# Will this change to a Trainium2 kernel pass its check?

The kernel runs 3 model parts in a row (loftr, wavlm, wan) on the 8 cores of one Trainium2 chip. It is written with Tile and Bass and kept as a source tree under src/, which a build step joins into one file. The check builds it, runs it in the instruction-level simulator with the race detector on, and compares the outputs with a reference. The source before the change passes.

## The change

~~~diff
--- a/src/loftr/front.py
+++ b/src/loftr/front.py
@@ -16,7 +16,7 @@
     s.at["percore"] = s.load(k["percore"][:, :], ins["percore"][bass.ds(me * 128, 128), :], k["percore"])
     for name in ("k", "v", "q"):
         s.tiles(("l", name), t["l_w" + name], ins["loftr_w_" + name])
-        if name == "q":
+        if name == "k":
             s.at["table"] = s.load(k["table"][:, :], ins["table"][:, 128:], k["table"])
     for lane, vectors in ((s.rows, (("g_a", 0), ("b_a", 6))), (s.small, (("g_m", 12), ("b_m", 18)))):
         for name, row in vectors:
--- a/src/schedule.py
+++ b/src/schedule.py
@@ -74,9 +74,6 @@
     wan.spread(h, k, n)
     wan.fold(h, n, range(0, 3))
     wan.keep_warm(h, k, 14)
-    x.after(w["w_xg1"][:, :, :, :])
-    x.gather((n["n_kv2g"][:, :, :, :, :].rearrange("p r t a c -> p r (t a c)"), flat3(n["n_kvs2"][:, :, :, :].rearrange("p t a c -> p t (a c)"))),
-             stream="quiet")
     with s.block(h, "stream_mod", gate=w["w_xg1"]):
         wan_loads.mod_columns(h, s, n, ins, 1)
     wavlm.feed_forward(h, k, w)
@@ -92,10 +89,7 @@
     x.gather((flat(n["n_ng"]), flat3(n["n_wn"])))
     wan.modulation(h, k, n, 1)
     x.gather((n["n_modg1"][:, :].rearrange("p (r c) -> p r c", r=8), n["n_msend1"][:, :]))
-    wan.normal_keys(h, k, n)
-    x.settle("quiet")
-    wan.turn_keys(h, k, n)
-    wan.keep_warm(h, k, 4)
+    wan.keep_warm(h, k, 8)
     with s.block(h, "stream_cq1", gate=n["n_ng"]):
         wan_loads.square(s, n, ins, "cq", range(1, 3))
         wan_loads.square(s, n, ins, "o", range(0, 2))
@@ -107,6 +101,9 @@
         wan_loads.square(s, n, ins, "o", range(2, 4))
     wan.self_attention(h, k, n)
     x.scatter((flat(n["n_recv"]), flat(n["n_send"])))
+    x.gather((n["n_kv2g"][:, :, :, :, :].rearrange("p r t a c -> p r (t a c)"), flat3(n["n_kvs2"][:, :, :, :].rearrange("p t a c -> p t (a c)"))),
+             stream="quiet")
+    x.settle("quiet")
     wan.keep_warm(h, k, 14)
     wan.spread_rest(h, n)
     wan.zeros(h, n)
--- a/src/wan/crosskv.py
+++ b/src/wan/crosskv.py
@@ -47,10 +47,11 @@
     dve.wait(act, norms.rsqrt(h, t["n_r2"][:, :], t["n_r2"][:, :], 1.0 / D, EPS))
     for tt in range(2):
         ins = nc.vector.tensor_scalar(_rows(t, tt), _rows(t, tt), t["n_r2"][:, tt : tt + 1], None, ALU.mult)
-    dve.up(ins)
-def turn_keys(h, k, t, banks):
+    return dve.up(ins)
+def turn_keys(h, k, t, banks, normed):
     nc, pe, act, dve = h.nc, h.pe, h.act, h.dve
     vecs = k["vecs2"]
+    pe.wait(dve, normed)
     act.wait(dve, dve.up(nc.vector.tensor_tensor(t["n_gg"][:, :], vecs[:, G_CQ : G_CQ + 12], vecs[:, G_CK : G_CK + 12], ALU.mult)))
     dve.wait(dve, dve.n)
     for b, bank in enumerate(banks):
--- a/src/wan/layer.py
+++ b/src/wan/layer.py
@@ -25,17 +25,6 @@
         h.pe.holds(*_names(t, "mem", "memT"), k["ident"], *h.bank[0:3])
         h.act.holds(t["n_memT"], h.bank[1])
         h.dve.holds(t["n_memT"], h.bank[0], h.bank[2])
-def normal_keys(h, k, t):
-    with h.section("wan_normal_keys"):
-        crosskv.normal_keys(h, k, t)
-        h.act.holds(*_names(t, "kv2g", "junk", "r2"))
-        h.dve.holds(*_names(t, "kv2g", "r2"))
-def turn_keys(h, k, t):
-    with h.section("wan_turn_keys"):
-        crosskv.turn_keys(h, k, t, h.bank[0:3])
-        h.pe.holds(t["n_kv2g"], k["ident"], *h.bank[0:3])
-        h.act.holds(*_names(t, "gg", "k2T"), h.bank[1])
-        h.dve.holds(*_names(t, "gg", "k2T"), k["vecs2"], h.bank[0], h.bank[2])
 def spread(h, k, t):
     with h.section("wan_spread"):
         mod.slot_bias(h, k, t, h.bank[5], mod.spread(h, t, 0))
@@ -94,15 +83,17 @@
 def token_stages(h, k, t, w):
     with h.section("wan_tokens"):
         x2b = tokens.output(h, k, t, w["w_y"][:, :, :])
-        q = tokens.queries(h, k, t, x2b)
-        cmix = tokens.cross(h, k, t, q)
+        normed = crosskv.normal_keys(h, k, t)
+        tokens.queries(h, k, t, x2b)
+        crosskv.turn_keys(h, k, t, [h.bank[i] for i in (3, 4, 2)], normed)
+        cmix = tokens.cross(h, k, t)
         x3b = tokens.cross_output(h, k, t, cmix)
         tokens.second_norm(h, k, t, x3b)
         h.table(GELU)
         h.pe.holds(*_names(t, "mixB", "bias", "x2b", "sq", "q2p", "k2T", "p2", "pT2", "kv2g", "cmix", "wco0", "wco1", "wco2", "wco3", "x3b"))
         h.pe.holds(k["pick64"], k["ones"], k["ident"], *h.bank)
-        h.act.holds(*_names(t, "x2", "x2b", "sq", "rs", "p2", "neg", "tot", "pT2", "cmix", "x3", "x3b", "c", "n", "mods"), *h.bank)
-        h.dve.holds(*_names(t, "mixB", "x2", "mods", "q2p", "rs", "neg", "tot", "p2", "pT2", "cmix", "x3", "c", "n"), w["w_y"], *h.bank)
+        h.act.holds(*_names(t, "x2", "x2b", "sq", "rs", "p2", "neg", "tot", "pT2", "cmix", "x3", "x3b", "c", "n", "mods", "kv2g", "junk", "r2", "gg", "k2T"), *h.bank)
+        h.dve.holds(*_names(t, "mixB", "x2", "mods", "q2p", "rs", "neg", "tot", "p2", "pT2", "cmix", "x3", "c", "n", "kv2g", "gg", "r2", "k2T"), w["w_y"], k["vecs2"], *h.bank)
 def feed_forward(h, k, t):
     with h.section("wan_ffn"):
         bias = k["vecs2"][:, B_UP : B_UP + 5]
--- a/src/wan/tokens.py
+++ b/src/wan/tokens.py
@@ -56,7 +56,6 @@
             kk = 6 * b + i
             ins = nc.tensor.matmul(total, lhsT=k["ones"][:, :], rhs=t["n_sq"][:, kk, :], start=kk == 0, stop=kk == KT - 1)
     act.wait(pe, pe.up(ins))
-    filler(h, k, h.bank[3])(4)
     scale = norms.rsqrt(h, t["n_rs"][:, :], total, 1.0 / D, EPS, factor=math.log(SCALE))
     dve.wait(act, scale)
     rs = t["n_rs"][:, :].unsqueeze(1).unsqueeze(1).to_broadcast([128, 3, 2, N])
@@ -64,10 +63,11 @@
         out = t["n_q2p"][:, 3 * b : 3 * b + 3, 0:4:3, :]
         ins = nc.vector.tensor_tensor(out, bank[:, 0:384].rearrange("p (a e n) -> p a e n", e=2, n=N), rs, ALU.mult)
     return dve.up(ins)
-def cross(h, k, t, q):
+def cross(h, k, t):
     have = []
     nc, pe, act, dve = h.nc, h.pe, h.act, h.dve
-    pe.wait(dve, q)
+    pe.wait(dve, dve.n)
+    pe.wait(act, act.n)
     def score(pair, out):
         for hh in range(2):
             ins = nc.tensor.matmul(
~~~

## Review

The diff moves the quiet gather of n_kv2g in src/schedule.py behind self_attention and the scatter, and moves normal_keys and turn_keys into token_stages. This look asks what order of sections, gathers, settles and stream blocks surrounds the old and new places of that gather.

~~~text
$ cat -n src/schedule.py | sed -n '55,134p'
55	    loftr.closing(h, k, l, n)
56	    loftr.feed_forward(h, k, l)
57	    wavlm.project(h, s, k, w, l["l_y"], l["l_y"][:, :, 0:NA])
58	    window(x, w)
59	    loftr.rows_out(h, k, l)
60	    wan.keep_warm(h, k, 16)
61	    with s.block(h, "stream_raw", gate=w["w_vn"], small=[s.late]):
62	        wavlm_loads.loads(s, w, ins, ("o",))
63	        wan_loads.mod_columns(h, s, n, ins, 0)
64	        wavlm_loads.ffn_loads(s, w, ins)
65	        wan_loads.slot_columns(h, s, n, ins)
66	        wan_loads.late_small(h, s.late, nc.sync, n, ins)
67	    wavlm.attention(h, k, w)
68	    wavlm.vector_table(h, k, w)
69	    wan.cond(h, k, n)
70	    wan.modulation(h, k, n, 0)
71	    x.gather((n["n_modg0"][:, :].rearrange("p (r c) -> p r c", r=8), n["n_msend0"][:, :]))
72	    wavlm.close_attention(h, k, w, l["l_y"], l["l_y"][:, :, 0:NA])
73	    x.gather(*((flat(w[f"w_xg{c}"]), flat3(w[f"w_nb{c}"])) for c in range(2)))
74	    wan.spread(h, k, n)
75	    wan.fold(h, n, range(0, 3))
76	    wan.keep_warm(h, k, 14)
77	    x.after(w["w_xg1"][:, :, :, :])
78	    x.gather((n["n_kv2g"][:, :, :, :, :].rearrange("p r t a c -> p r (t a c)"), flat3(n["n_kvs2"][:, :, :, :].rearrange("p t a c -> p t (a c)"))),
79	             stream="quiet")
80	    with s.block(h, "stream_mod", gate=w["w_xg1"]):
81	        wan_loads.mod_columns(h, s, n, ins, 1)
82	    wavlm.feed_forward(h, k, w)
83	    x.scatter(*((flat(w[f"w_parts{c}"]), flat(w[f"w_part{c}"])) for c in range(2)))
84	    wan.rope_tables(h, k, n)
85	    wan.fold(h, n, range(3, 6))
86	    wan.keep_warm(h, k, 8)
87	    with s.block(h, "stream_cq3", gate=w["w_parts1"]):
88	        wan_loads.square(s, n, ins, "cq", range(3, 4))
89	        wan_loads.square(s, n, ins, "cq", range(0, 1))
90	    wavlm.finish(h, k, w)
91	    wan.input_norm(h, k, n, w)
92	    x.gather((flat(n["n_ng"]), flat3(n["n_wn"])))
93	    wan.modulation(h, k, n, 1)
94	    x.gather((n["n_modg1"][:, :].rearrange("p (r c) -> p r c", r=8), n["n_msend1"][:, :]))
95	    wan.normal_keys(h, k, n)
96	    x.settle("quiet")
97	    wan.turn_keys(h, k, n)
98	    wan.keep_warm(h, k, 4)
99	    with s.block(h, "stream_cq1", gate=n["n_ng"]):
100	        wan_loads.square(s, n, ins, "cq", range(1, 3))
101	        wan_loads.square(s, n, ins, "o", range(0, 2))
102	    wan.queries_keys(h, k, n)
103	    x.gather((n["n_sg"][:, :], n["n_srow"][:, :]), pattern="R p f -> S (R p) f")
104	    wan.values_rope(h, k, n)
105	    wan.keep_warm(h, k, 6, bank=5)
106	    with s.block(h, "stream_co", gate=n["n_sg"]):
107	        wan_loads.square(s, n, ins, "o", range(2, 4))
108	    wan.self_attention(h, k, n)
109	    x.scatter((flat(n["n_recv"]), flat(n["n_send"])))
110	    wan.keep_warm(h, k, 14)
111	    wan.spread_rest(h, n)
112	    wan.zeros(h, n)
113	    wavlm.rows_out(h, k, w)
114	    with s.block(h, "stream_last", gate=n["n_recv"]):
115	        wan_loads.square(s, n, ins, "co", range(0, 4))
116	    wan.token_stages(h, k, n, w)
117	    with s.block(h, "stream_ffn", small=[s.bias]):
118	        wan_loads.feed_forward(s, n, ins)
119	        for rows in (y0, y1):
120	            rows.clear(s.bias, nc.sync, n["n_zero"])
121	    x.gather(*((flat(n[f"n_hg{c}"]), flat3(n[f"n_h3{c}"])) for c in range(4)))
122	    x.after(n["n_hg3"][:, :, :, :])
123	    y0.send(x, l["l_ynat"])
124	    y1.send(x, w["w_ynat"])
125	    gate = nc.sync.keepalive_nop([nc.sync.lower_ap(n["n_hg3"][:, :, :, :])])
126	    with tc.issue_after(gate.ins):
127	        y0.store(nc.sync, outs[0][0 : 8 * NA, :], 0, NA)
128	        y0.store(nc.sync, outs[0][8 * NA :, :], NA, NB)
129	        y1.store(nc.sync, outs[1][:, :])
130	    wan.keep_warm(h, k, 12)
131	    x.settle_all()
132	    wan.feed_forward(h, k, n)
133	    x.scatter(*((flat(n[f"n_parts{c}"]), flat(n[f"n_part{c}"])) for c in range(4)))
134	    wan.finish(h, k, n)
~~~

src/schedule.py 77-97 held the quiet gather behind w_xg1 and settled it before turn_keys; the change puts gather and settle after line 109, ahead of stream_last and token_stages. Hazards: n_kvs2 overlapping other tiles in its longer life, n_kv2g overlapping other tiles at its new place, lost waits, counts reached early. From the imported wan package in the diff: where does the layout in src/wan/plan.py place these tiles and their neighbours?

~~~text
$ cat -n src/wan/plan.py | sed -n '1,80p'
1	from src.common.arena import BF16, F32
2	ROWS = [
3	    ("n_wmod0", [128, 12, 384], BF16, "W1", 36864),
4	    ("n_wmod1", [128, 12, 768], BF16, "W1", 46080),
5	    *((f"n_wo{q}", [128, 3, 1536], BF16, "W1", 9216 * q) for q in range(4)),
6	    *((f"n_wcq{q}", [128, 3, 1536], BF16, "W1", 36864 + 9216 * q) for q in range(4)),
7	    *((f"n_wco{q}", [128, 3, 1536], BF16, "W2", 9216 * q) for q in range(4)),
8	    ("n_wup", [128, 12, 560], BF16, "W1", 0),
9	    ("n_wdown", [112, 5, 1536], BF16, "W1", 13440),
10	    *((f"n_hg{c}", [128, 8, 3, 64], BF16, "W1", 36864 + 3072 * c) for c in range(4)),
11	    *((f"n_part{c}", [128, 8, 3, 64], BF16, "W1", 49152 + 3072 * c) for c in range(4)),
12	    *((f"n_parts{c}", [128, 8, 3, 64], BF16, "W1", 61440 + 3072 * c) for c in range(4)),
13	    ("n_raw", [128, 12, 3, 256], BF16, "W1", 0),
14	    ("n_wckv", [128, 12, 384], BF16, "WM", 18432),
15	    ("n_wf", [128, 6, 6, 128], BF16, "WF", 0),
16	    ("n_mem", [128, 2, 1536], BF16, "W2", 36864),
17	    ("n_memT", [128, 12, 256], BF16, "W2", 27648),
18	    ("n_junk", [128, 1536], BF16, "AC", 33472),
19	    ("n_junk32", [128, 2, 3, 128], F32, "W2", 30720),
20	    ("n_kvs2", [128, 2, 2, 192], BF16, "WM", 12288),
21	    ("n_kv2g", [128, 8, 2, 2, 192], BF16, "WM", 0),
22	    ("n_k2T", [128, 12, 256], BF16, "WM", 12288),
23	    ("n_modg0", [128, 24], F32, "CK", 15456),
24	    ("n_modg1", [128, 48], F32, "CK", 15552),
25	    ("n_mods", [128, 72], F32, "CK", 15744),
26	    ("n_sc", [128, 12], BF16, "CK", 16032),
27	    ("n_mod0", [128, 12], BF16, "CK", 16064),
28	    ("n_bslot", [128, 8], F32, "CK", 16096),
29	    ("n_btmp", [128, 6], F32, "CK", 16320),
30	    ("n_msend0", [128, 3], F32, "CK", 16160),
31	    ("n_msend1", [128, 6], F32, "CK", 16192),
32	    ("n_gg", [128, 12], F32, "CK", 16224),
33	    ("n_r2", [128, 2], F32, "CK", 16288),
34	    ("n_bias", [12, 4, 128], BF16, "CK", 7264),
35	    ("n_bckv", [1, 384], BF16, "CK", 5152),
36	    ("n_wn", [128, 6, 64], BF16, "AC", 29888),
37	    ("n_ng", [128, 8, 6, 64], BF16, "W2", 18432),
38	    ("n_csn", [128, 12, 64], BF16, "W1", 64512),
39	    ("n_dup", [128, 12, 128], BF16, "W2", 24576),
40	    ("n_cs", [128, 2, 768], BF16, "WM", 24576),
41	    ("n_kq", [128, 1792], BF16, "AC", 0),
42	    ("n_rot", [128, 1792], BF16, "AC", 3584),
43	    ("n_sqr", [128, 2, 512], BF16, "AC", 7168),
44	    ("n_t1", [128, 2, 512], BF16, "AC", 9216),
45	    ("n_t2", [128, 2, 512], BF16, "AC", 33472),
46	    ("n_rk", [128, 512], F32, "AC", 11264),
47	    ("n_p", [128, 3, 512], BF16, "AC", 13312),
48	    ("n_v", [128, 4, 256], BF16, "AC", 16384),
49	    ("n_pT", [128, 4, 768], BF16, "WM", 18432),
50	    ("n_srow", [1, 1024], BF16, "AC", 25280),
51	    ("n_sg", [8, 1024], BF16, "AC", 31424),
52	    ("n_neg", [128, 6], F32, "AC", 23296),
53	    ("n_tot", [128, 6], F32, "AC", 23328),
54	    ("n_rq", [128, 6], F32, "AC", 23360),
55	    ("n_send", [128, 8, 2, 64], BF16, "AC", 18432),
56	    ("n_recv", [128, 8, 2, 64], BF16, "AC", 20480),
57	    ("n_mixB", [128, 4, 64], BF16, "AC", 22784),
58	    ("n_x2", [128, 12, 64], F32, "W2", 36864),
59	    ("n_x2b", [128, 12, 64], BF16, "W2", 39936),
60	    ("n_x3", [128, 12, 64], F32, "W2", 41472),
61	    ("n_x3b", [128, 12, 64], BF16, "W2", 44544),
62	    ("n_q2p", [128, 6, 4, 64], BF16, "AC", 0),
63	    ("n_p2", [128, 6, 256], BF16, "AC", 3072),
64	    ("n_pT2", [128, 12, 128], BF16, "AC", 6144),
65	    ("n_cmix", [128, 12, 64], BF16, "AC", 9216),
66	    ("n_c", [128, 12, 64], F32, "AC", 10752),
67	    ("n_sq", [128, 12, 64], BF16, "AC", 13824),
68	    ("n_n", [128, 12, 64], BF16, "AC", 15360),
69	    *((f"n_h3{c}", [128, 3, 64], BF16, "AC", 16896 + 384 * c) for c in range(4)),
70	    ("n_rs", [128, 64], F32, "AC", 22528),
71	    ("n_hid", [112, 5, 512], BF16, "WM", 18432),
72	    ("n_y", [128, 12, 64], BF16, "AC", 0),
73	    ("n_zero", [128, 768], BF16, "AC", 33472),
74	    ("n_ynat0", [64, 768], BF16, "AC", 3072),
75	    ("n_ynat1", [64, 768], BF16, "AC", 4608),
76	    ("n_yall0", [64, 8, 768], BF16, "WM", 0),
77	    ("n_yall1", [64, 8, 768], BF16, "AC", 6144),
78	]
~~~

src/wan/plan.py puts n_junk at AC 33472 with 3072 bytes (1536 BF16, line 18) and n_zero at the same AC 33472 (line 73); schedule.py writes zeros at 112 and clears with n_zero at 120, while normal_keys now runs between. Where are n_zero and n_junk written, read and made live, and who turns ROWS into memory?

~~~text
$ grep -rnE 'n_zero|n_junk"|"junk"|"zero"|def zeros|ROWS|arena' src
src/wan/config.py:6:UP_ROWS, UP_TILES = 112, 5
src/wan/config.py:9:ROWS_USED = 87
src/wan/layer.py:5:from src.wan.config import B_UP, KA, KB, KT, QA, QB, UP_ROWS, UP_TILES
src/wan/layer.py:31:        h.act.holds(*_names(t, "kv2g", "junk", "r2"))
src/wan/layer.py:89:def zeros(h, t):
src/wan/layer.py:90:    with h.section("wan_zeros"):
src/wan/layer.py:91:        h.nc.gpsimd.memset(t["n_zero"][:, :], 0.0)
src/wan/layer.py:93:        h.pool.holds(t["n_q2p"], t["n_zero"])
src/wan/layer.py:110:        have = ffn.up(h, x=x, w=t["n_wup"], bias=bias, hid=t["n_hid"], tiles=UP_TILES, rows=UP_ROWS, banks=h.bank)
src/wan/layer.py:117:        ffn.down(h, hid=t["n_hid"], w=t["n_wdown"], part=part, tiles=UP_TILES, rows=UP_ROWS, banks=h.bank, have=have, reuse=UP_TILES)
src/wan/crosskv.py:45:        junk = t["n_junk"][:, :].rearrange("p (r c) -> p r c", r=8)
src/wan/plan.py:1:from src.common.arena import BF16, F32
src/wan/plan.py:2:ROWS = [
src/wan/plan.py:18:    ("n_junk", [128, 1536], BF16, "AC", 33472),
src/wan/plan.py:73:    ("n_zero", [128, 768], BF16, "AC", 33472),
src/wavlm/layer.py:3:from src.wan.config import ROWS_USED
src/wavlm/layer.py:16:        vectors.turn(h, k["vecs2"], k["rows2"], 0, ROWS_USED, k["ident"], h.bank[7])
src/wavlm/layer.py:19:def zeros(h, k, t):
src/wavlm/plan.py:1:from src.common.arena import BF16, F32
src/wavlm/plan.py:2:ROWS = [
src/schedule.py:2:from src.common.arena import Arena, BF16
src/schedule.py:3:from src.common.exchange import ROWS, Exchange
src/schedule.py:24:    arena = Arena(nc)
src/schedule.py:29:    k = arena.plan(consts.ROWS)
src/schedule.py:30:    l, w, n = arena.plan(loftr_plan.ROWS), arena.plan(wavlm_plan.ROWS), arena.plan(wan_plan.ROWS)
src/schedule.py:41:    x.scatter((l["l_got"][:, :], l["l_send"][:, :]), pattern=ROWS)
src/schedule.py:46:    x.scatter((l["l_pab"][:, :], l["l_pre"][:, :]), pattern=ROWS)
src/schedule.py:120:            rows.clear(s.bias, nc.sync, n["n_zero"])
src/common/arena.py:15:        self.fence = nc.alloc_sbuf_tensor("arena", [128, TOTAL], mybir.dt.uint8, align_bytes=32)
src/common/consts.py:3:from src.common.arena import BF16, F32
src/common/consts.py:8:ROWS = [
src/common/exchange.py:6:GATHER, SCATTER, ROWS = "R p f -> S p R f", "R p S f -> S p R f", "R (S p) f -> S (R p) f"
src/loftr/plan.py:1:from src.common.arena import BF16, F32
src/loftr/plan.py:2:ROWS = [
src/build.py:3:The modules import each other as usual, by full path: "from src.common.arena import place", "from src.common import arena".
~~~

The layout lines of src/wan/plan.py name src/common/arena as the import in line 1. This look asks how a placed tile becomes live there, and what happens to a tile when another tile over the same bytes is taken.

~~~text
$ cat -n src/common/arena.py | sed -n '1,80p'
1	from concourse import mybir
2	BF16, F32 = mybir.dt.bfloat16, mybir.dt.float32
3	SIZES = dict(W1=73728, W2=46080, WM=27648, WF=9216, CK=16384, AC=38912)
4	def region_starts():
5	    at, out = 0, {}
6	    for name, size in SIZES.items():
7	        out[name] = at
8	        at += size
9	    return out, at
10	STARTS, TOTAL = region_starts()
11	class Arena:
12	    def __init__(self, nc):
13	        self.nc = nc
14	        self.base = -(-nc.sbuf_base // 32) * 32
15	        self.fence = nc.alloc_sbuf_tensor("arena", [128, TOTAL], mybir.dt.uint8, align_bytes=32)
16	        self.placed = {}
17	    def place(self, name, shape, dtype, region, offset=0):
18	        size = mybir.dt.size(dtype)
19	        for n in shape[1:]:
20	            size *= n
21	        assert offset % 32 == 0 and offset + size <= SIZES[region], (name, offset, size, region)
22	        t = self.nc.alloc_sbuf_tensor_at(name, list(shape), dtype, offset=self.base + STARTS[region] + offset)
23	        self.placed[name] = t
24	        return t
25	    def plan(self, rows):
26	        return {name: self.place(name, shape, dtype, region, offset) for name, shape, dtype, region, offset in rows}
~~~

src/common/arena.py lines 17-24 place tensors at fixed byte offsets, so n_junk and n_zero share AC 33472 in the same arena; the layer writes n_zero with a gpsimd memset. From that grep, src/wan/crosskv.py line 45 uses n_junk: which engine writes it, how many bytes, and what waits stand before it?

~~~text
$ cat -n src/wan/crosskv.py | sed -n '28,80p'
28	            ins = nc.tensor.matmul(out, lhsT=t["n_memT"][:, kk, tt * 128 : tt * 128 + 128], rhs=t["n_wckv"][:, kk, :], start=False, stop=kk == 11)
29	        counts.append(pe.up(ins))
30	    return counts
31	def store(h, t, banks, counts):
32	    nc, act, dve = h.nc, h.act, h.dve
33	    for tt, bank in enumerate(banks):
34	        lane, copy = (act, nc.scalar.copy) if tt else (dve, nc.vector.tensor_copy)
35	        lane.wait(h.pe, counts[tt])
36	        lane.holds(t["n_kvs2"], at=lane.up(copy(t["n_kvs2"][:, tt, :, :], bank[:, 0:384].rearrange("p (a c) -> p a c", a=2))))
37	def pieces(head):
38	    core, at = divmod(head * 128, 192)
39	    return [(core, at, 128, 0)] if at <= 64 else [(core, at, 64, 0), (core + 1, 0, 64, 64)]
40	def _rows(t, tt):
41	    return t["n_kv2g"][:, :, tt, 0, :]
42	def normal_keys(h, k, t):
43	    nc, act, dve = h.nc, h.act, h.dve
44	    for tt in range(2):
45	        junk = t["n_junk"][:, :].rearrange("p (r c) -> p r c", r=8)
46	        act.then(nc.scalar.activation(junk, _rows(t, tt), ACT.Square, accum_out=t["n_r2"][:, tt : tt + 1]))
47	    dve.wait(act, norms.rsqrt(h, t["n_r2"][:, :], t["n_r2"][:, :], 1.0 / D, EPS))
48	    for tt in range(2):
49	        ins = nc.vector.tensor_scalar(_rows(t, tt), _rows(t, tt), t["n_r2"][:, tt : tt + 1], None, ALU.mult)
50	    dve.up(ins)
51	def turn_keys(h, k, t, banks):
52	    nc, pe, act, dve = h.nc, h.pe, h.act, h.dve
53	    vecs = k["vecs2"]
54	    act.wait(dve, dve.up(nc.vector.tensor_tensor(t["n_gg"][:, :], vecs[:, G_CQ : G_CQ + 12], vecs[:, G_CK : G_CK + 12], ALU.mult)))
55	    dve.wait(dve, dve.n)
56	    for b, bank in enumerate(banks):
57	        view = bank[:, :].bitcast(BF16)
58	        for i in range(4):
59	            head = b * 4 + i
60	            for tt in range(2):
61	                for core, c, width, row in pieces(head):
62	                    out = view[row : row + width, i * 256 + tt * 128 : i * 256 + tt * 128 + 128]
63	                    ins = nc.tensor.transpose(out, _rows(t, tt)[:, core, c : c + width], k["ident"][:, :])
64	        turned = pe.up(ins)
65	        lane = act if b % 2 else dve
66	        lane.wait(pe, turned)
67	        for i in range(4):
68	            head = b * 4 + i
69	            out, src, g = t["n_k2T"][:, head, :], view[:, i * 256 : i * 256 + 256], t["n_gg"][:, head : head + 1]
70	            if lane is act:
71	                ins = nc.scalar.activation(out, src, ACT.Copy, scale=g)
72	            else:
73	                ins = nc.vector.tensor_scalar(out, src, g, None, ALU.mult)
74	        lane.up(ins)
~~~

The schedule lines 119-120 call clear on y0 and y1 with s.bias, nc.sync and n_zero behind token_stages. This look asks where clear, send and holds are defined, so that the reader of n_zero and what orders it can be opened.

~~~text
$ grep -rnE 'def (clear|holds|block|section|settle|settle_all|after|gather|_send|send|store|wait|up|keep_warm|_names)\b|class ' src
src/wan/layer.py:6:def _names(t, *ns):
src/wan/layer.py:18:def keep_warm(h, k, count, bank=7):
src/wan/crosskv.py:31:def store(h, t, banks, counts):
src/wan/loads.py:8:    def up(dst, src):
src/wavlm/layer.py:6:def _names(t, *names):
src/wavlm/qkv.py:19:    def up(dst, src):
src/common/arena.py:11:class Arena:
src/common/stream.py:4:class Stream:
src/common/stream.py:11:    def block(self, h, name, gate=None, small=()):
src/common/lanes.py:3:class Lane:
src/common/lanes.py:6:    def up(self, ins, by=1):
src/common/lanes.py:13:    def wait(self, lane, count):
src/common/lanes.py:16:    def holds(self, *tensors, at=None):
src/common/lanes.py:18:class Hands:
src/common/lanes.py:37:    def section(self, name, extra=()):
src/common/root.py:1:class Rows:
src/common/root.py:5:    def clear(self, lane, engine, zero):
src/common/root.py:10:    def send(self, x, src):
src/common/root.py:12:    def store(self, engine, out, first=0, rows=None):
src/common/ffn.py:4:def up(h, *, x, w, bias, hid, tiles, rows, banks):
src/common/exchange.py:7:class Exchange:
src/common/exchange.py:10:    def settle_all(self):
src/common/exchange.py:13:    def settle(self, stream):
src/common/exchange.py:43:    def gather(self, *pairs, pattern=GATHER, stream=None):
src/common/exchange.py:47:    def after(self, arrived):
src/loftr/layer.py:6:def _names(t, *names):
src/loftr/front.py:65:    def wait(tile, kk):
src/build.py:43:class Module:
src/build.py:112:            self.edit(n.lineno, line.index(n.name.encode(), line.index(b"class " if isinstance(n, ast.ClassDef) else b"def ", n.col_offset) + 4), n.name, self.prefix + n.name)
~~~

src/wan/crosskv.py line 46 has the activation write all 1536 columns of n_junk with squares, and normal_keys issues no wait before that loop. The grep pointed to src/common/root.py line 5 for clear: which memory does clear read through its zero argument, and to what output bytes does it copy?

~~~text
$ cat -n src/common/root.py | sed -n '1,30p'
1	class Rows:
2	    def __init__(self, nc, name, rows, dtype):
3	        self.nc, self.rows = nc, rows
4	        self.all = nc.dram_tensor(name, [8, rows, 768], dtype)
5	    def clear(self, lane, engine, zero):
6	        dst = self.all[:, :, :].rearrange("r p f -> (r p f)").rearrange("(a b f) -> a b f", a=128, f=768)
7	        src = zero[:, :].unsqueeze(1).to_broadcast([128, self.rows * 8 // 128, 768])
8	        lane.up(engine.dma_start(out=dst, in_=src), 16)
9	        lane.holds(self.all, zero)
10	    def send(self, x, src):
11	        x.direct([self.all[:, :, :]], lambda rank: [(self.all[rank, :, :], src[:, :])], lambda rank: [0], "root")
12	    def store(self, engine, out, first=0, rows=None):
13	        rows = rows or self.rows
14	        engine.dma_start(out=out.rearrange("(r p) f -> r p f", p=rows), in_=self.all[:, first : first + rows, :])
~~~

The grep pointed to src/common/lanes.py line 18 for Hands and line 37 for section, which hold the token stages of the diff. This look asks how a section orders its writes, such as n_junk, against accesses outside it like the memset of n_zero and the clear.

~~~text
$ cat -n src/common/lanes.py | sed -n '1,75p'
1	from contextlib import contextmanager
2	LN_EXP, GELU = "natural_log_exp_and_others", "gelu_apprx_tanh_and_others"
3	class Lane:
4	    def __init__(self, tc, engine, name):
5	        self.e, self.sem, self.n, self.held = engine, tc.alloc_semaphore(name), 0, []
6	    def up(self, ins, by=1):
7	        ins.then_inc(self.sem, by)
8	        self.n += by
9	        return self.n
10	    def then(self, ins):
11	        self.wait(self, self.up(ins))
12	        return self.n
13	    def wait(self, lane, count):
14	        if count:
15	            self.e.wait_ge(lane.sem, count)
16	    def holds(self, *tensors, at=None):
17	        self.held.append((at, [t[:] for t in tensors]))
18	class Hands:
19	    def __init__(self, tc):
20	        self.tc, self.nc = tc, tc.nc
21	        nc = tc.nc
22	        self.pe, self.act, self.dve, self.pool = (
23	            Lane(tc, e, n) for e, n in ((nc.tensor, "pe"), (nc.scalar, "act"), (nc.vector, "dve"), (nc.gpsimd, "pool"))
24	        )
25	        self.sp = Lane(tc, nc.sync, "sp")
26	        self.lanes = [self.pe, self.act, self.dve, self.pool, self.sp]
27	        self._me = {}
28	        self.bank = [nc.alloc_psum_tensor(f"bank{i}", [128, 512]) for i in range(8)]
29	    def me(self, engine):
30	        key = str(engine.engine)
31	        if key not in self._me:
32	            self._me[key] = engine.partition_id()
33	        return self._me[key]
34	    def table(self, name):
35	        self.nc.scalar.preload_act_table_set(name)
36	    @contextmanager
37	    def section(self, name, extra=()):
38	        done = {}
39	        lanes = [*self.lanes, *extra]
40	        for lane in lanes:
41	            lane.n, lane.held = 0, []
42	        with self.tc.tile_critical(name=name, done=done):
43	            yield
44	            for lane in lanes:
45	                assert lane.n or not lane.held, f"{name}: {lane.sem} holds tensors but never counts"
46	                if lane.n:
47	                    done[(lane.sem, lane.n)] = []
48	                for at, tensors in lane.held:
49	                    done.setdefault((lane.sem, at or lane.n), []).extend(tensors)
~~~

The diff edits src/wan/layer.py, where the zeros section at lines 89-93 holds n_zero and token_stages now holds n_junk. This look asks whether anything rewrites n_zero after the token stages and which tiles the neighbouring sections hold.

~~~text
$ cat -n src/wan/layer.py | sed -n '60,125p'
60	    with h.section("wan_input"):
61	        close.input_norm(h, k, t, w, lambda i: None)
62	        h.pe.holds(w["w_y"], w["w_sq"], k["ones"], *h.bank[6:8])
63	        h.act.holds(w["w_c"], w["w_sq"], w["w_rs"], h.bank[7])
64	        h.dve.holds(w["w_y"], w["w_c"], w["w_rs"], t["n_wn"], *h.bank[6:8])
65	def queries_keys(h, k, t):
66	    with h.section("wan_qk"):
67	        qkv.project(h, k, t)
68	        h.pe.holds(*_names(t, "ng", "wf", "sqr"), k["cols"], *h.bank[0:6])
69	        h.act.holds(*_names(t, "sqr", "bslot"), *h.bank[0:6])
70	        h.dve.holds(*_names(t, "kq", "bslot"), k["vecs2"], *h.bank[0:6])
71	def values_rope(h, k, t):
72	    with h.section("wan_rope"):
73	        done = []
74	        for i, slot in enumerate((KA, KB, QA, QB)):
75	            done.append(rope.rotate(
76	                h, k, t, at=qkv.AT[slot], n=qkv.WIDTH[slot], bank=h.bank[i], buffer=i % 2, free=done[i - 2] if i > 1 else 0,
77	                table=512 if slot == QB else 0))
78	        qkv.values(h, t)
79	        h.pe.holds(*_names(t, "ng", "wf", "kq"), k["swap"], *h.bank[0:4], *h.bank[6:8])
80	        h.act.holds(t["n_v"], *h.bank[6:8])
81	        h.dve.holds(*_names(t, "v", "kq", "cs", "t1", "t2", "rot"), *h.bank[0:4], *h.bank[6:8])
82	def self_attention(h, k, t):
83	    with h.section("wan_selfatt"):
84	        keys, rq = selfatt.scales(h, k, t)
85	        selfatt.attention(h, k, t, keys, rq)
86	        h.pe.holds(*_names(t, "sg", "rot", "p", "v", "pT"), k["ones"], k["ident"], *h.bank)
87	        h.act.holds(*_names(t, "rk", "rq", "p", "neg", "tot", "pT", "send", "bslot"), *h.bank)
88	        h.dve.holds(*_names(t, "rk", "rq", "rot", "p", "neg", "tot", "pT", "send", "bslot"), k["percore"], *h.bank)
89	def zeros(h, t):
90	    with h.section("wan_zeros"):
91	        h.nc.gpsimd.memset(t["n_zero"][:, :], 0.0)
92	        h.pool.up(h.nc.gpsimd.memset(t["n_q2p"][:, :, 1:3, :], 0.0))
93	        h.pool.holds(t["n_q2p"], t["n_zero"])
94	def token_stages(h, k, t, w):
95	    with h.section("wan_tokens"):
96	        x2b = tokens.output(h, k, t, w["w_y"][:, :, :])
97	        q = tokens.queries(h, k, t, x2b)
98	        cmix = tokens.cross(h, k, t, q)
99	        x3b = tokens.cross_output(h, k, t, cmix)
100	        tokens.second_norm(h, k, t, x3b)
101	        h.table(GELU)
102	        h.pe.holds(*_names(t, "mixB", "bias", "x2b", "sq", "q2p", "k2T", "p2", "pT2", "kv2g", "cmix", "wco0", "wco1", "wco2", "wco3", "x3b"))
103	        h.pe.holds(k["pick64"], k["ones"], k["ident"], *h.bank)
104	        h.act.holds(*_names(t, "x2", "x2b", "sq", "rs", "p2", "neg", "tot", "pT2", "cmix", "x3", "x3b", "c", "n", "mods"), *h.bank)
105	        h.dve.holds(*_names(t, "mixB", "x2", "mods", "q2p", "rs", "neg", "tot", "p2", "pT2", "cmix", "x3", "c", "n"), w["w_y"], *h.bank)
106	def feed_forward(h, k, t):
107	    with h.section("wan_ffn"):
108	        bias = k["vecs2"][:, B_UP : B_UP + 5]
109	        x = _names(t, *(f"hg{c}" for c in range(4)))
110	        have = ffn.up(h, x=x, w=t["n_wup"], bias=bias, hid=t["n_hid"], tiles=UP_TILES, rows=UP_ROWS, banks=h.bank)
111	        h.pool.wait(h.act, have[0])
112	        for b in range(2):
113	            ins = h.nc.gpsimd.memset(t[f"n_yall{b}"][:, :, :], 0.0)
114	        h.pool.up(ins)
115	        h.pool.holds(*_names(t, "yall0", "yall1"))
116	        part = _names(t, *(f"part{c}" for c in range(4)))
117	        ffn.down(h, hid=t["n_hid"], w=t["n_wdown"], part=part, tiles=UP_TILES, rows=UP_ROWS, banks=h.bank, have=have, reuse=UP_TILES)
118	        h.pe.holds(*x, *_names(t, "wup", "wdown", "hid"), *h.bank)
119	        h.act.holds(t["n_hid"], k["vecs2"], *h.bank)
120	        h.dve.holds(*h.bank)
121	def finish(h, k, t):
122	    with h.section("wan_finish"):
123	        close.finish(h, k, t)
124	        h.pe.holds(*_names(t, "parts0", "parts1", "parts2", "parts3", "bias", "y"), k["pick64"], k["ident"], *h.bank[0:4])
125	        h.act.holds(*_names(t, "x2", "y"), *h.bank[0:4])
~~~

src/common/root.py lines 5-8 fill the whole DRAM rows from n_zero, src/wan/layer.py 89-93 writes n_zero before token_stages. The diff gives turn_keys banks 3, 4 and 2 after queries and before cross: which banks do output, queries and cross in src/wan/tokens.py use, and who reads them?

~~~text
$ cat -n src/wan/tokens.py | sed -n '1,80p'
1	import math
2	from concourse import mybir
3	from src.common import attend, matmul, norms
4	from src.common.warm import filler
5	from src.wan.crosskv import pieces
6	from src.wan.config import D, EPS, GATE1, KT, N, SCALE, SCALE2, SHIFT2
7	ALU, ACT = mybir.AluOpType, mybir.ActivationFunctionType
8	def tiles(bank, n=N):
9	    return bank[:, 0 : 6 * n].rearrange("p (k n) -> p k n", n=n)
10	def quarters(t, name):
11	    return lambda k: t[f"n_w{name}{k // 3}"][:, k % 3, :]
12	def gated(h, t, *, banks, done, gate, base, out, at=0):
13	    nc, dve = h.nc, h.dve
14	    counts = []
15	    for b, bank in enumerate(banks):
16	        cols = slice(at + 6 * b, at + 6 * b + 6)
17	        dve.wait(h.pe, done[b])
18	        dve.then(nc.vector.tensor_tensor(
19	            t[out][:, cols, :], tiles(bank), t["n_mods"][:, gate + 6 * b : gate + 6 * b + 6].unsqueeze(2).to_broadcast([128, 6, N]), ALU.mult))
20	        counts.append(dve.up(nc.vector.tensor_tensor(t[out][:, cols, :], t[out][:, cols, :], base(b), ALU.add)))
21	    return counts
22	def halves(wait, counts):
23	    return [lambda c=c: wait(c) for c in counts]
24	def output(h, k, t, y):
25	    nc, pe, act, dve = h.nc, h.pe, h.act, h.dve
26	    recv = t["n_recv"]
27	    pairs = recv[:, :, :, :].rearrange("p (j e) a n -> p j e a n", e=2)
28	    mixB = dve.up(nc.vector.tensor_tensor(t["n_mixB"][:, :, :], pairs[:, :, 0, 1, :], pairs[:, :, 1, 1, :], ALU.add))
29	    def mix(head):
30	        j, i = divmod(head, 3)
31	        return t["n_mixB"][:, j, :] if i == 1 else recv[:, 2 * j + i // 2, 0, :]
32	    done = matmul.square(
33	        h, banks=h.bank[2:4], w=quarters(t, "o"), x=mix, bias=t["n_bias"][:, 0, :], pick=k["pick64"],
34	        ready=[lambda: pe.wait(dve, mixB), lambda: None])
35	    pe.holds(*(t[f"n_wo{q}"] for q in range(4)), t["n_recv"], at=done[1])
36	    filler(h, k, h.bank[5])(3)
37	    x2 = gated(h, t, banks=h.bank[2:4], done=done, gate=GATE1, base=lambda b: y, out="n_x2")
38	    counts = []
39	    for b in range(2):
40	        act.wait(dve, x2[b])
41	        counts.append(act.up(nc.scalar.copy(t["n_x2b"][:, 6 * b : 6 * b + 6, :], t["n_x2"][:, 6 * b : 6 * b + 6, :])))
42	    return counts
43	def queries(h, k, t, x2b):
44	    nc, pe, act, dve = h.nc, h.pe, h.act, h.dve
45	    banks = h.bank[5:7]
46	    done = matmul.square(
47	        h, banks=banks, w=quarters(t, "cq"), x=t["n_x2b"], bias=t["n_bias"][:, 1, :], pick=k["pick64"],
48	        ready=halves(lambda c: pe.wait(act, c), x2b))
49	    pe.holds(*(t[f"n_wcq{q}"] for q in range(4)), at=done[1])
50	    total = h.bank[7][:, 0:N]
51	    for b, bank in enumerate(banks):
52	        act.wait(pe, done[b])
53	        sq = act.up(nc.scalar.activation(t["n_sq"][:, 6 * b : 6 * b + 6, :], tiles(bank), ACT.Square))
54	        pe.wait(act, sq)
55	        for i in range(6):
56	            kk = 6 * b + i
57	            ins = nc.tensor.matmul(total, lhsT=k["ones"][:, :], rhs=t["n_sq"][:, kk, :], start=kk == 0, stop=kk == KT - 1)
58	    act.wait(pe, pe.up(ins))
59	    filler(h, k, h.bank[3])(4)
60	    scale = norms.rsqrt(h, t["n_rs"][:, :], total, 1.0 / D, EPS, factor=math.log(SCALE))
61	    dve.wait(act, scale)
62	    rs = t["n_rs"][:, :].unsqueeze(1).unsqueeze(1).to_broadcast([128, 3, 2, N])
63	    for b, bank in enumerate(banks):
64	        out = t["n_q2p"][:, 3 * b : 3 * b + 3, 0:4:3, :]
65	        ins = nc.vector.tensor_tensor(out, bank[:, 0:384].rearrange("p (a e n) -> p a e n", e=2, n=N), rs, ALU.mult)
66	    return dve.up(ins)
67	def cross(h, k, t, q):
68	    have = []
69	    nc, pe, act, dve = h.nc, h.pe, h.act, h.dve
70	    pe.wait(dve, q)
71	    def score(pair, out):
72	        for hh in range(2):
73	            ins = nc.tensor.matmul(
74	                out, lhsT=t["n_q2p"][:, pair, 2 * hh : 2 * hh + 2, :], rhs=t["n_k2T"][:, 2 * pair + hh, :],
75	                start=hh == 0, stop=hh == 1, skip_group_check=True,
76	            )
77	        return ins
78	    done = attend.weights(
79	        h, k, score=score, banks=h.bank[0:3], p=t["n_p2"], pT=t["n_pT2"], neg=t["n_neg"], total=t["n_tot"], turn_banks=h.bank[3:5],
80	        fill=filler(h, k, h.bank[7]),
~~~

src/common/root.py line 11 sends rows through direct with root targets, and line 14 stores the rows from first on, all of them by default, to an output. The grep named src/common/exchange.py: how do gather streams and settle count their arrivals?

~~~text
$ cat -n src/common/exchange.py | sed -n '1,80p'
1	from contextlib import ExitStack
2	from src.common.direct import send_all
3	ALL = [list(range(8))]
4	RING = 8
5	STREAMS = 3
6	GATHER, SCATTER, ROWS = "R p f -> S p R f", "R p S f -> S p R f", "R (S p) f -> S (R p) f"
7	class Exchange:
8	    def __init__(self, tc):
9	        self.tc, self.last, self.open, self.taken, self.turn = tc, None, {}, 0, 0
10	    def settle_all(self):
11	        for stream in list(self.open):
12	            self.settle(stream)
13	    def settle(self, stream):
14	        if stream in self.open:
15	            cc, slot, count, sources, _ = self.open.pop(stream)
16	            cc.wait_inc(slot, count, acquire_for_writing=sources, block_collective=True)
17	    def _take(self, slots, stream):
18	        self.settle(stream)
19	        self.taken += slots
20	        for other in [o for o, sends in self.open.items() if self.taken - sends[-1] > RING]:
21	            self.settle(other)
22	    def _sends(self, pairs, stream=None, **how):
23	        tc = self.tc
24	        if stream is None:
25	            stream = self.turn % STREAMS
26	            self.turn += 1
27	        with ExitStack() as stack:
28	            if self.last is not None:
29	                stack.enter_context(tc.issue_after(self.last))
30	            self._take(len(pairs) + 1, stream)
31	            outs = [dst for dst, _ in pairs]
32	            cc = stack.enter_context(tc.collective(replica_groups=ALL, shared_outs=outs, sems=len(pairs) + 1, stream=stream))
33	            *slots, sent = cc.sems
34	            incs = [
35	                cc.remote_dma_broadcast_einops(dst, src, remote_sem=got, local_sem=sent, **how)
36	                for got, (dst, src) in zip(slots, pairs)
37	            ]
38	            for got, inc, (dst, _) in zip(slots, incs, pairs):
39	                cc.wait_inc(got, inc, acquire=[dst])
40	            own = tc.nc.gpsimd.remote_dma_broadcast_local_sem_inc * len(pairs)
41	            self.open[stream] = (cc, sent, own, [src for _, src in pairs], self.taken - len(pairs) - 1)
42	            self.last = cc.last_trigger.ins
43	    def gather(self, *pairs, pattern=GATHER, stream=None):
44	        self._sends(pairs, stream=stream, repeat=pattern)
45	    def scatter(self, *pairs, pattern=SCATTER):
46	        self._sends(pairs, rearrange=pattern)
47	    def after(self, arrived):
48	        pool = self.tc.nc.gpsimd
49	        with self.tc.issue_after(self.last):
50	            gate = pool.keepalive_nop([pool.lower_ap(arrived)])
51	        self.last = gate.ins
52	    def direct(self, outs, parcels, targets, stream):
53	        tc = self.tc
54	        with ExitStack() as stack:
55	            if self.last is not None:
56	                stack.enter_context(tc.issue_after(self.last))
57	            self._take(len(outs) + 1, stream)
58	            cc = stack.enter_context(tc.collective(
59	                replica_groups=ALL, shared_outs=outs, sems=len(outs) + 1, stream=stream, alternate_barrier_sems=True))
60	            send_all(tc, cc, parcels, targets, outs)
~~~

In src/common/exchange.py 13-16, settle takes a stream off the open ones and calls wait_inc on its send semaphore; in src/wan/tokens.py output and queries use banks 2, 3, 5, 6 and 7, cross uses 0 to 4 and 7, and output's DVE reads of 2 and 3 precede normed. Open: clear reads n_zero bytes that n_junk holds since src/wan/crosskv.py line 46. Does lib/concourse reject a read of bytes last written through another overlapping tensor, or let the values pass?

~~~text
$ grep -rnE 'another tensor|other tensor|overwritten by|clobber|stale (read|data)|last writer|was written (by|through|as)|different tensor|[Uu]ninitiali[sz]ed|alloc_sbuf_tensor_at' lib/concourse
(library or docs, not printed)
~~~

The grep in lib/concourse pointed to lines 453-465 of bass_interp_rust.pyi, whose comment says of the check, on by default, that a read raises on bytes never written or most recently written via another tensor. Those lines do not show the check's settings, which stay unread. Does the changed kernel stop at the read of n_zero in src/common/root.py line 8?

## Verdict

1. The change gathers n_kv2g after self_attention and moves normal_keys and turn_keys into token_stages. 2. Before, normal_keys (schedule.py 95) wrote n_junk before zeros (112) filled n_zero and clear (120) read it. Now normal_keys runs between 112 and 120. 3. plan.py 18 puts n_junk at AC 33472 for 1536*2 = 3072 bytes; line 73 puts n_zero at AC 33472 for 768*2 = 1536 bytes, so n_junk covers all of n_zero. arena.py 17-24 gives fixed offsets without slot tracking. 4. crosskv.py 45-46 writes squares over the whole n_junk; the src grep shows one n_zero write, layer.py 91, before that. root.py 7-8 then DMAs n_zero into the rows. This fires as a read of another tensor's bytes, which the simulator's default check raises on; if that check were off, likely wrong values. 5. Quiet gather: plan.py 20 and 22 make n_k2T overlap n_kvs2 at WM 12288, but settle (exchange.py 13-16) still precedes token_stages; closed. 6. Banks: output's DVE reads of banks 2 and 3 (tokens.py 18, 37) precede normed, for which PE waits; queries uses 5, 6 and 7; cross waits for dve.n and act.n. Closed by these lines. 7. The order of the table load in front.py and the neighbours of n_junk beyond n_zero stay open, weighed lower.

Forecast: bad read.

## The check

~~~text
tile_stack_loftr_wavlm_wan.py: 40 modules, 2068 lines
E   concourse.bass_interp.WorkerFailure: Worker process crashed during simulation: 1 (exit code 1), 2 (exit code 1), 3 (exit code 1), 4 (exit code 1), 5 (exit code 1), 6 (exit code 1), 7 (exit code 1), 8 (exit code 1)
E   Worker 1 raised RuntimeError: Attempt to read data for sbuf tensor timed_kernel/n_zero_274 (id: 187) accessed memory that's potentially conflicting with
E     - timed_kernel/n_junk_216 (debug: Some(OpDebugInfo(OpDebugInfoData { op_name: None, tensorizer_id: None, filename: Some("tile_stack_loftr_wavlm_wan.py"), lineno: Some(25), bass_funcname: Some("common_arena__Arena.place"), kernel_name: Some("test_tile_stack_loftr_wavlm_wan:timed_kernel"), 
E    [len(self.mem_ids) = 191]
E   caused by RuntimeError: in instruction I-4790: OpDebugInfo(OpDebugInfoData { op_name: None, tensorizer_id: None, filename: Some("tile_stack_loftr_wavlm_wan.py"), lineno: Some(178), bass_funcname: Some("common_root__Rows.clear"), kernel_name: Some("test_tile_stack_loftr_wavlm_wan:timed_kernel"), 
E   (The other workers' errors are in this exception's `raised`, and on stderr.)
1 failed
~~~

## Finding the cause

The run stopped, so the question is answered yes: clear read n_zero while its bytes were last written through n_junk. A new place for n_junk needs 3072 bytes free during the token stages. Which tiles of all plans, including l_ynat and w_ynat from schedule.py 123-124, lie in regions AC and WM?

~~~text
$ grep -rnE '"(AC|WM)"|_ynat"' src
src/wan/plan.py:14:    ("n_wckv", [128, 12, 384], BF16, "WM", 18432),
src/wan/plan.py:18:    ("n_junk", [128, 1536], BF16, "AC", 33472),
src/wan/plan.py:20:    ("n_kvs2", [128, 2, 2, 192], BF16, "WM", 12288),
src/wan/plan.py:21:    ("n_kv2g", [128, 8, 2, 2, 192], BF16, "WM", 0),
src/wan/plan.py:22:    ("n_k2T", [128, 12, 256], BF16, "WM", 12288),
src/wan/plan.py:36:    ("n_wn", [128, 6, 64], BF16, "AC", 29888),
src/wan/plan.py:40:    ("n_cs", [128, 2, 768], BF16, "WM", 24576),
src/wan/plan.py:41:    ("n_kq", [128, 1792], BF16, "AC", 0),
src/wan/plan.py:42:    ("n_rot", [128, 1792], BF16, "AC", 3584),
src/wan/plan.py:43:    ("n_sqr", [128, 2, 512], BF16, "AC", 7168),
src/wan/plan.py:44:    ("n_t1", [128, 2, 512], BF16, "AC", 9216),
src/wan/plan.py:45:    ("n_t2", [128, 2, 512], BF16, "AC", 33472),
src/wan/plan.py:46:    ("n_rk", [128, 512], F32, "AC", 11264),
src/wan/plan.py:47:    ("n_p", [128, 3, 512], BF16, "AC", 13312),
src/wan/plan.py:48:    ("n_v", [128, 4, 256], BF16, "AC", 16384),
src/wan/plan.py:49:    ("n_pT", [128, 4, 768], BF16, "WM", 18432),
src/wan/plan.py:50:    ("n_srow", [1, 1024], BF16, "AC", 25280),
src/wan/plan.py:51:    ("n_sg", [8, 1024], BF16, "AC", 31424),
src/wan/plan.py:52:    ("n_neg", [128, 6], F32, "AC", 23296),
src/wan/plan.py:53:    ("n_tot", [128, 6], F32, "AC", 23328),
src/wan/plan.py:54:    ("n_rq", [128, 6], F32, "AC", 23360),
src/wan/plan.py:55:    ("n_send", [128, 8, 2, 64], BF16, "AC", 18432),
src/wan/plan.py:56:    ("n_recv", [128, 8, 2, 64], BF16, "AC", 20480),
src/wan/plan.py:57:    ("n_mixB", [128, 4, 64], BF16, "AC", 22784),
src/wan/plan.py:62:    ("n_q2p", [128, 6, 4, 64], BF16, "AC", 0),
src/wan/plan.py:63:    ("n_p2", [128, 6, 256], BF16, "AC", 3072),
src/wan/plan.py:64:    ("n_pT2", [128, 12, 128], BF16, "AC", 6144),
src/wan/plan.py:65:    ("n_cmix", [128, 12, 64], BF16, "AC", 9216),
src/wan/plan.py:66:    ("n_c", [128, 12, 64], F32, "AC", 10752),
src/wan/plan.py:67:    ("n_sq", [128, 12, 64], BF16, "AC", 13824),
src/wan/plan.py:68:    ("n_n", [128, 12, 64], BF16, "AC", 15360),
src/wan/plan.py:69:    *((f"n_h3{c}", [128, 3, 64], BF16, "AC", 16896 + 384 * c) for c in range(4)),
src/wan/plan.py:70:    ("n_rs", [128, 64], F32, "AC", 22528),
src/wan/plan.py:71:    ("n_hid", [112, 5, 512], BF16, "WM", 18432),
src/wan/plan.py:72:    ("n_y", [128, 12, 64], BF16, "AC", 0),
src/wan/plan.py:73:    ("n_zero", [128, 768], BF16, "AC", 33472),
src/wan/plan.py:74:    ("n_ynat0", [64, 768], BF16, "AC", 3072),
src/wan/plan.py:75:    ("n_ynat1", [64, 768], BF16, "AC", 4608),
src/wan/plan.py:76:    ("n_yall0", [64, 8, 768], BF16, "WM", 0),
src/wan/plan.py:77:    ("n_yall1", [64, 8, 768], BF16, "AC", 6144),
(92 lines in all)
~~~

The first 40 of 92 lines showed the wan plan: n_cs at WM 24576 (2*768*2 = 3072 bytes) exactly fits n_junk, but the lines do not reach the wavlm and loftr plans, so the question on l_ynat and w_ynat stays open. Which wavlm tiles lie in AC and WM?

~~~text
$ grep -rnE '"(AC|WM)"|_ynat"' src/wavlm/plan.py
16:    ("w_kg", [128, 4, 6, 64], BF16, "AC", 12288),
17:    ("w_ks", [128, 6, 64], BF16, "AC", 18432),
18:    ("w_neg", [128, 6], F32, "AC", 19200),
19:    ("w_sum", [128, 6], F32, "AC", 19232),
20:    ("w_x1", [128, 6, 64], F32, "AC", 19456),
21:    ("w_x1b", [128, 6, 64], BF16, "AC", 20992),
22:    ("w_rs", [128, 64], F32, "AC", 21760),
23:    ("w_sq", [128, 6, 64], BF16, "AC", 22016),
24:    ("w_p", [128, 6, 256], BF16, "AC", 25280),
25:    ("w_pT", [128, 12, 128], BF16, "AC", 28352),
26:    ("w_c", [128, 6, 64], F32, "AC", 31424),
27:    ("w_n", [128, 6, 64], F32, "AC", 32960),
28:    *((f"w_nb{c}", [128, 3, 64], BF16, "AC", 34496 + 384 * c) for c in range(2)),
29:    ("w_hid", [128, 3, 512], BF16, "AC", 35264),
33:    ("w_x2", [128, 6, 64], F32, "AC", 25280),
34:    ("w_x2b", [128, 6, 64], BF16, "AC", 26816),
35:    ("w_y", [128, 6, 64], BF16, "AC", 27584),
36:    ("w_ynat", [64, 768], BF16, "AC", 28352),
~~~

l_ynat of the loftr plan is sent at schedule.py 123, behind the token stages. Which loftr tiles lie in regions AC and WM, and where is l_ynat placed?

~~~text
$ grep -rnE '"(AC|WM)"|_ynat"' src/loftr/plan.py
12:    ("l_xrow", [80, 768], BF16, "AC", 1856),
13:    ("l_xT", [128, 6, 80], BF16, "AC", 3392),
14:    ("l_c", [128, 6, 80], F32, "AC", 4352),
15:    ("l_sq", [128, 6, 80], BF16, "AC", 6272),
16:    ("l_rs", [128, 80], F32, "AC", 7232),
17:    ("l_n", [128, 6, 80], BF16, "AC", 7552),
18:    ("l_h", [128, 6, 80], BF16, "AC", 8512),
19:    ("l_kT", [128, 6, 80], BF16, "AC", 9472),
20:    ("l_e1", [128, 480], F32, "AC", 10432),
21:    ("l_e2", [128, 480], F32, "AC", 12352),
22:    ("l_qa", [128, 12, 128], BF16, "WM", 0),
23:    ("l_qb", [128, 12, 128], BF16, "WM", 3072),
24:    ("l_v1", [80, 12, 65], BF16, "AC", 16192),
25:    ("l_knat", [80, 768], BF16, "AC", 17760),
26:    ("l_send", [128, 780], BF16, "AC", 19296),
27:    ("l_got", [128, 780], BF16, "AC", 26496),
28:    ("l_pre", [128, 780], BF16, "AC", 28064),
29:    ("l_pab", [128, 780], BF16, "AC", 29632),
30:    ("l_sm", [80, 12, 128], BF16, "WM", 6144),
31:    ("l_x1", [128, 6, 80], F32, "AC", 36864),
32:    ("l_mix", [80, 768], BF16, "AC", 10432),
33:    ("l_mixT", [128, 6, 80], BF16, "AC", 12352),
34:    ("l_x1b", [128, 6, 80], BF16, "AC", 17760),
35:    ("l_hid", [128, 12, 80], BF16, "AC", 20864),
36:    ("l_y", [128, 6, 80], BF16, "AC", 22784),
37:    ("l_ynat", [80, 768], BF16, "AC", 23744),
~~~

The rope holds in src/wan/layer.py line 70 list cs for the DVE; n_cs at WM 24576 is the candidate place for n_junk. Where in src is n_cs written and read, so that it can be seen dead by the token stages?

~~~text
$ grep -rnE 'n_cs"|"cs"' src
src/wan/layer.py:46:        h.act.holds(t["n_cs"], h.bank[5])
src/wan/layer.py:47:        h.dve.holds(*_names(t, "csn", "dup", "cs"), h.bank[4])
src/wan/layer.py:70:        h.dve.holds(*_names(t, "v", "kq", "cs", "t1", "t2", "rot"), *h.bank[0:4], *h.bank[6:8])
src/wan/rope.py:16:        lane.up(copy(t["n_cs"][:, b, :], view))
src/wan/rope.py:21:    cos, sin = (t["n_cs"][:, i, table : table + n] for i in (0, 1))
src/wan/plan.py:40:    ("n_cs", [128, 2, 768], BF16, "WM", 24576),
~~~

The wavlm plan puts w_ynat at AC 28352 and the loftr plan puts l_ynat at AC 23744; loftr's WM tiles start at 0, 3072 and 6144, wavlm lists none in WM; n_cs is read in src/wan/rope.py line 21, and layer.py line 70 lists it in the rope section's holds. Does n_junk at WM 24576 pass the check?

The message names n_zero, read in Rows.clear (src/common/root.py line 8), as conflicting with n_junk. src/wan/plan.py places both at AC 33472, n_junk with 3072 bytes and n_zero with 1536. The change moves normal_keys into token_stages, so its Square activations (src/wan/crosskv.py line 46) write n_junk after wan.zeros has filled n_zero and before clear reads it. The setting-off line is the added call normed = crosskv.normal_keys(h, k, t) in src/wan/layer.py. The cure places n_junk at WM 24576, where its 3072 bytes end at 27648, the size of WM. The later tiles there in the wan plan are n_hid, ending at 18432 + 5*512*2 = 23552, and n_yall0, ending at 8*768*2 = 12288; n_cs belongs to the earlier rope section.

~~~diff
--- a/src/wan/plan.py
+++ b/src/wan/plan.py
@@ -15,7 +15,7 @@
     ("n_wf", [128, 6, 6, 128], BF16, "WF", 0),
     ("n_mem", [128, 2, 1536], BF16, "W2", 36864),
     ("n_memT", [128, 12, 256], BF16, "W2", 27648),
-    ("n_junk", [128, 1536], BF16, "AC", 33472),
+    ("n_junk", [128, 1536], BF16, "WM", 24576),
     ("n_junk32", [128, 2, 3, 128], F32, "W2", 30720),
     ("n_kvs2", [128, 2, 2, 192], BF16, "WM", 12288),
     ("n_kv2g", [128, 8, 2, 2, 192], BF16, "WM", 0),
~~~

The check likely passes: clear reads n_zero with its zeros intact, and n_junk overwrites the bytes of n_cs, whose rope readers come in an earlier section. The remaining risk is an order in the moved key stages that the race detector has not yet reported.

~~~text
tile_stack_loftr_wavlm_wan.py: 40 modules, 2068 lines
Relative error of output 0 in the simulator: 3.018e-03
Relative error of output 1 in the simulator: 8.437e-03
Relative error of output 2 in the simulator: 8.076e-03
1 passed
~~~

## Why

In src/wan/plan.py the change left n_junk (3072 bytes) and n_zero (1536 bytes) both at AC 33472. It moved normal_keys from before wan.zeros into token_stages, which runs between wan.zeros and the clear calls of src/schedule.py. The Square activations of src/wan/crosskv.py line 46 therefore wrote n_junk over the zeros before Rows.clear in src/common/root.py read n_zero. The failing run names that read of n_zero as potentially conflicting with n_junk, in Rows.clear. Moving n_junk alone to WM 24576 let the check pass, which isolates the shared placement under the new order. Across these versions, clear read n_zero without an error where n_junk was written before the memset of n_zero or lay at other bytes, and failed where n_junk was written over those bytes between memset and clear.

Read before the verdict: src/schedule.py:55-134, src/wan/plan.py:1-80, src/common/arena.py:1-80, src/wan/crosskv.py:28-80, src/common/root.py:1-30, src/common/lanes.py:1-75, src/wan/layer.py:60-125, src/wan/tokens.py:1-80, src/common/exchange.py:1-80.
